# Will this change to a Trainium2 kernel pass its check?

The kernel runs 3 model parts in a row (tinyllama, hgrn, minicpm2) on the 8 cores of one Trainium2 chip. It is written with Tile and Bass and kept as a source tree under src/, which a build step joins into one file. The check builds it, runs it in the instruction-level simulator with the race detector on, and compares the outputs with a reference. The source before the change passes.

## The change

~~~diff
--- a/src/minicpm2/attention.py
+++ b/src/minicpm2/attention.py
@@ -1,17 +1,18 @@
 from src.common import softmax
 from src.common.types import BF16, P
 from src.minicpm2.config import E, G, HEADS, PAIRS, PAST, POS_TILES
-def scores(kit):
+def scores(kit, meanwhile):
     nc = kit.nc
     qb, kT = kit.kept.pop("m_qb"), kit.kept.pop("m_kT")
     s = kit.bank("wide", [HEADS, 1024])
     for lo, hi in ((0, 512), (512, PAST + 1)):
         for i in range(PAIRS):
-            done = nc.tensor.matmul(s[:, lo:hi], qb[:, i * HEADS : (i + 1) * HEADS], kT[:, i, lo:hi], start=i == 0, stop=i == PAIRS - 1)
+            nc.tensor.matmul(s[:, lo:hi], qb[:, i * HEADS : (i + 1) * HEADS], kT[:, i, lo:hi], start=i == 0, stop=i == PAIRS - 1)
     p, pT, top, total = (kit.take(f"m_{name}") for name in ("p", "pT", "top", "sum"))
     diag = kit.kept.pop("m_diag")
     softmax.exponentials(kit, s[:, 0 : PAST + 1], p[:], top[:], total[:])
     softmax.divide(kit, p[:], total[:])
+    meanwhile()
     ps = kit.bank("tr", [P, POS_TILES + 1, HEADS], dtype=BF16)
     for slot in range(POS_TILES + 1):
         j = slot % POS_TILES
@@ -19,7 +20,6 @@
     nc.vector.tensor_copy(pT[:, 0 : POS_TILES + 1, :], ps[:])
     nc.vector.tensor_mul(diag[:, 0, :], kit.consts.ident[0:HEADS, 0:HEADS], p[:, PAST : PAST + 1].to_broadcast([HEADS, HEADS]))
     kit.kept["m_weights"] = (pT, diag)
-    return done
 def mix(kit):
     nc = kit.nc
     pT, diag = kit.kept.pop("m_weights")
--- a/src/minicpm2/plan.py
+++ b/src/minicpm2/plan.py
@@ -10,8 +10,8 @@
     Buf("m_w_once", (P, KT, (G + 2) * E), BF16, "h_ffn", "h_close"),
     Buf("m_w_qkv", (P, KT, QKV), BF16, "h_close", "m_qkv"),
     Buf("m_w_o", (E, G, D), BF16, "h_ffn", "m_mix"),
-    *weights.bufs("m_w_gate", KT, HID, 1, "h_ffn", "m_ffn"),
-    *weights.bufs("m_w_up", KT, HID, 1, "h_ffn", "m_ffn"),
+    *weights.bufs("m_w_gate", KT, HID, 1, "m_qkv", "m_ffn"),
+    *weights.bufs("m_w_up", KT, HID, 1, "m_qkv", "m_ffn"),
     Buf("m_w_down", (P, HID_TILES, D), BF16, "m_qkv", "m_ffn"),
     Buf("m_rot", (P, P), BF16, "start", "m_qkv"),
     Buf("m_pick", (P, E), BF16, "start", "m_mix"),
--- a/src/schedule.py
+++ b/src/schedule.py
@@ -99,7 +99,7 @@
     h_enter.send_sums(kit, 1)
     mark, send_mix = project(kit, 1)
     send_mix()
-    push(m_qkv.loads(kit) + m_oproj.loads(kit) + m_ffn.loads(kit), after=mark)
+    push(m_qkv.loads(kit) + m_oproj.loads(kit), after=mark)
     for c in range(COUNT):
         h_oproj.run(kit, c)
     behind, ahead = (h_ffn.gate_up(kit, c) for c in range(COUNT))
@@ -126,15 +126,14 @@
     done = Outputs(kit)
     tok = done.turn(1, kit.kept["h_y"][1])
     mark = m_qkv.run(kit)
-    kit.stream.push(m_ffn.down_loads(kit), after=mark)
+    kit.stream.push(m_ffn.loads(kit) + m_ffn.down_loads(kit), after=mark)
     done.store(1, tok, kit.outs[1], after=mark)
-    m_attention.scores(kit)
+    m_attention.scores(kit, meanwhile=lambda: outputs.store_kept(kit, 0, kit.outs[0]))
     m_attention.mix(kit)
     m_oproj.run(kit, meanwhile=lambda: steps.run(rest))
     m_ffn.run(kit, meanwhile=lambda: last_stores(kit, done))
     m_close.run(kit)
 def last_stores(kit, done):
     done.store(0, done.turn(0, kit.kept["h_y"][0]), kit.outs[1])
-    for c in range(COUNT):
-        outputs.store_kept(kit, c, kit.outs[0])
+    outputs.store_kept(kit, 1, kit.outs[0])
 
~~~

## Review

The diff moves the pushes of m_ffn.loads from after the projection mark to after the m_qkv mark, and shortens two weight buffers' lifetimes in plan.py. This look at the hunk in src/schedule.py asks in which order pushes, stores and the steps stand around those two places.

~~~text
$ cat -n src/schedule.py | sed -n '80,145p'
80	    push(loads[4:] + t_ffn.down_loads(kit) + h_project.loads(kit) + h_oproj.loads(kit) + h_ffn.loads(kit), after=mark)
81	    steps.run(wave[1:])
82	    t_ffn.down(kit, 0)
83	def second_layer(kit):
84	    push = kit.stream.push
85	    wave = t_ffn.gate_up(kit, 1).wave_steps(4)
86	    steps.run(wave[:1])
87	    h_enter.fold_gain(kit)
88	    steps.run(wave[1:3])
89	    t_ffn.close(kit, 0)
90	    h_enter.send(kit, 0)
91	    steps.run(wave[3:])
92	    push(h_ffn.down_loads(kit))
93	    h_enter.send_sums(kit, 0)
94	    t_ffn.down(kit, 1)
95	    send_mix = project(kit, 0)[1]
96	    t_ffn.close(kit, 1)
97	    h_enter.send(kit, 1)
98	    send_mix()
99	    h_enter.send_sums(kit, 1)
100	    mark, send_mix = project(kit, 1)
101	    send_mix()
102	    push(m_qkv.loads(kit) + m_oproj.loads(kit) + m_ffn.loads(kit), after=mark)
103	    for c in range(COUNT):
104	        h_oproj.run(kit, c)
105	    behind, ahead = (h_ffn.gate_up(kit, c) for c in range(COUNT))
106	    behind.held = True
107	    up = ahead.steps()
108	    push(m_cache.value_loads(kit), after=up[0]())
109	    m_setup.blanks(kit)
110	    steps.run(up[1:])
111	    steps.run(behind.steps()[:2])
112	    rest = h_ffn.down(kit, 0).steps()
113	    steps.run(h_ffn.down(kit, 1).steps())
114	    with kit.tc.issue_after(m_qkv.enter(kit).ins):
115	        m_qkv.double(kit)
116	    steps.run(behind.steps()[2:])
117	    behind.send()
118	    return rest
119	def project(kit, c):
120	    groups = h_project.steps(kit, c)
121	    first = groups[0]()
122	    kept = outputs.keep(kit, c, kit.kept["h_in"][c][0])
123	    steps.run(groups[1:])
124	    return first, lambda: h_oproj.send(kit, c, after=kept)
125	def third_layer(kit, rest):
126	    done = Outputs(kit)
127	    tok = done.turn(1, kit.kept["h_y"][1])
128	    mark = m_qkv.run(kit)
129	    kit.stream.push(m_ffn.down_loads(kit), after=mark)
130	    done.store(1, tok, kit.outs[1], after=mark)
131	    m_attention.scores(kit)
132	    m_attention.mix(kit)
133	    m_oproj.run(kit, meanwhile=lambda: steps.run(rest))
134	    m_ffn.run(kit, meanwhile=lambda: last_stores(kit, done))
135	    m_close.run(kit)
136	def last_stores(kit, done):
137	    done.store(0, done.turn(0, kit.kept["h_y"][0]), kit.outs[1])
138	    for c in range(COUNT):
139	        outputs.store_kept(kit, c, kit.outs[0])
~~~

In this source before the change, line 102 pushes m_ffn.loads after the projection mark and line 129 pushes m_ffn.down_loads after the m_qkv mark; the diff joins the two pushes there. Open hazard: m_w_gate and m_w_up may land on bytes of buffers still live from m_qkv on. This look at the plan file as it stands before the change asks which stages and buffers share that span.

~~~text
$ cat -n src/minicpm2/plan.py | sed -n '1,60p'
1	from src.common import weights
2	from src.common.arena import Buf
3	from src.common.types import BF16, F32, P
4	from src.minicpm2.config import B, D, E, G, HEADS, HID, HID_TILES, KT, PAIRS, PAST, POS_TILES
5	ROW = PAST + 1
6	QKV = G * 2 * E + 2 * E + E
7	PLAN = [
8	    Buf("m_v_sb", (P, B, POS_TILES * E), BF16, "h_ffn", "m_attend"),
9	    Buf("m_kT", (P, PAIRS, ROW), BF16, "t_mix", "m_attend"),
10	    Buf("m_w_once", (P, KT, (G + 2) * E), BF16, "h_ffn", "h_close"),
11	    Buf("m_w_qkv", (P, KT, QKV), BF16, "h_close", "m_qkv"),
12	    Buf("m_w_o", (E, G, D), BF16, "h_ffn", "m_mix"),
13	    *weights.bufs("m_w_gate", KT, HID, 1, "h_ffn", "m_ffn"),
14	    *weights.bufs("m_w_up", KT, HID, 1, "h_ffn", "m_ffn"),
15	    Buf("m_w_down", (P, HID_TILES, D), BF16, "m_qkv", "m_ffn"),
16	    Buf("m_rot", (P, P), BF16, "start", "m_qkv"),
17	    Buf("m_pick", (P, E), BF16, "start", "m_mix"),
18	    Buf("m_spread", (B, HEADS), BF16, "start", "m_attend"),
19	    Buf("m_qb", (P, (PAIRS + 1) * HEADS), BF16, "h_ffn1", "m_attend"),
20	    Buf("m_x_own", (P, 2, B), BF16, "h_close", "m_qkv"),
21	    Buf("m_sq", (P, KT, B), BF16, "m_qkv", "m_ffn"),
22	    Buf("m_xg", (P, KT, B), BF16, "m_qkv", "m_qkv"),
23	    Buf("m_rstd_col", (B, 1), F32, "m_qkv", "m_qkv"),
24	    Buf("m_rstd_split", (B, 2, 1), BF16, "m_qkv", "m_qkv"),
25	    Buf("m_rstd", (P, B), F32, "m_qkv", "m_qkv"),
26	    Buf("m_raw", (P, G + 1, B), BF16, "m_qkv", "m_qkv"),
27	    Buf("m_v_new", (B, 2, E), BF16, "m_qkv", "m_attend"),
28	    Buf("m_v_rep", (HEADS, P), BF16, "m_qkv", "m_attend"),
29	    Buf("m_p", (HEADS, ROW), BF16, "m_attend", "m_attend"),
30	    Buf("m_top", (HEADS, 1), F32, "m_attend", "m_attend"),
31	    Buf("m_sum", (HEADS, 1), F32, "m_attend", "m_attend"),
32	    Buf("m_pT", (P, POS_TILES + 3, HEADS), BF16, "m_attend", "m_attend"),
33	    Buf("m_diag", (HEADS, 2, HEADS), BF16, "h_ffn1", "m_attend"),
34	    Buf("m_halves", (P, HEADS), BF16, "m_attend", "m_mix"),
35	    Buf("m_mix", (E, B, G), BF16, "m_mix", "m_mix"),
36	    Buf("m_part", (P, KT, B), BF16, "m_mix", "m_ffn"),
37	    Buf("m_x1", (P, KT, B), F32, "m_mix", "m_close"),
38	    Buf("m_gx", (P, KT, B), BF16, "m_ffn", "m_ffn"),
39	    Buf("m_sq2", (P, KT, B), BF16, "m_ffn", "m_ffn"),
40	    Buf("m_rstd2", (B, 1), F32, "m_ffn", "m_ffn"),
41	    Buf("m_rstd2_split", (B, 2, 1), BF16, "m_ffn", "m_ffn"),
42	    Buf("m_rstd_t", (P, B), F32, "m_ffn", "m_ffn"),
43	    Buf("m_both", (P, 2, HID_TILES, B), F32, "m_ffn", "m_ffn"),
44	    Buf("m_act", (P, HID_TILES, B), F32, "m_ffn", "m_ffn"),
45	    Buf("m_hid", (P, HID_TILES, B), BF16, "m_ffn", "m_ffn"),
46	    Buf("m_last", (P, KT, B), BF16, "m_ffn", "m_close"),
47	    Buf("m_y", (P, KT, B), BF16, "m_close", "end"),
48	    Buf("m_y_tok", (B, D), BF16, "m_close", "end"),
49	]
~~~

Line 11 keeps m_w_qkv from h_close to m_qkv; lines 22 to 26 list buffers live in m_qkv; the two weights would start in m_qkv. Line 2 imports Buf from src.common.arena. This look asks how that file turns first and last stages into offsets, and how it takes a tile.

~~~text
$ cat -n src/common/arena.py | sed -n '1,70p'
1	from dataclasses import dataclass
2	from concourse import mybir
3	from src.common.chunks import BLOCK, COUNT, H, fill
4	from src.common.epochs import INDEX
5	ALIGN = 64
6	LIMIT = 212_736
7	SMALL = 1024
8	SEED = 7
9	@dataclass(frozen=True)
10	class Buf:
11	    name: str
12	    shape: tuple
13	    dtype: object
14	    born: str
15	    dies: str
16	    @property
17	    def bytes(self):
18	        n = mybir.dt.size(self.dtype)
19	        for extent in self.shape[1:]:
20	            n *= extent
21	        return -(-n // ALIGN) * ALIGN
22	    def meets(self, other):
23	        return INDEX[self.born] <= INDEX[other.dies] and INDEX[other.born] <= INDEX[self.dies]
24	def each(name, shape, dtype, born, dies):
25	    return [Buf(f"{name}{c}", fill(shape, c), dtype, born, dies) for c in range(COUNT)]
26	def split_col(name, born, dies):
27	    out = each(name, (BLOCK, H), mybir.dt.float32, born, dies)
28	    return out + [Buf(f"{name}{c}_split", fill((BLOCK, 2, H), c), mybir.dt.bfloat16, born, dies) for c in range(COUNT)]
29	def fit(order):
30	    at, top, placed = {}, 0, []
31	    for b in order:
32	        spot = 0
33	        for lo, hi in sorted((at[p.name], at[p.name] + p.bytes) for p in placed if p.meets(b)):
34	            if spot + b.bytes <= lo:
35	                break
36	            spot = max(spot, hi)
37	        at[b.name] = spot
38	        top = max(top, spot + b.bytes)
39	        placed.append(b)
40	    return at, top
41	def pack(bufs, rounds=600):
42	    order = sorted(bufs, key=lambda b: (b.bytes < SMALL, INDEX[b.born] - INDEX[b.dies], -b.bytes))
43	    large = sum(b.bytes >= SMALL for b in bufs)
44	    at, top = fit(order)
45	    seed = SEED
46	    for _ in range(rounds):
47	        if top <= LIMIT:
48	            break
49	        seed = (seed * 1103515245 + 12345) % 2**31
50	        i, j = seed // 7 % large, seed // 7919 % large
51	        trial = list(order)
52	        trial.insert(j, trial.pop(i))
53	        found = fit(trial)
54	        if found[1] <= top:
55	            order, (at, top) = trial, found
56	    assert top <= LIMIT, f"the plan needs {top} bytes a partition"
57	    return at
58	class Arena:
59	    def __init__(self, pool, bufs):
60	        self.pool, self.bufs, self.at = pool, {b.name: b for b in bufs}, pack(bufs)
61	        assert len(self.bufs) == len(bufs), "two buffers of one name"
62	    def take(self, name):
63	        b = self.bufs.pop(name)
64	        return self.pool.tile(list(b.shape), b.dtype, name=name, offset=self.at[name])
65	    def again(self, name):
66	        b = self.bufs[name]
67	        return self.pool.tile(list(b.shape), b.dtype, name=name, offset=self.at[name])
68	    def take_chunks(self, name, count):
69	        return [self.take(f"{name}{i}") for i in range(count)]
~~~

Lines 22 to 23 count both end stages as live, and line 64 takes a tile at a fixed offset. Hazards now named: shared bytes of the weights, the release order of a store moved into scores, and queue order. This look follows store_kept from the diff: which tiles, queues and order does it use?

~~~text
$ cat -n src/common/outputs.py | sed -n '1,60p'
1	from src.common.arena import Buf, each
2	from src.common.chunks import BLOCK, BLOCKS, H, STARTS, T
3	from src.common.types import BF16, CORES, P
4	PLAN = [
5	    *each("y_tok", (BLOCK, H, 2 * P), BF16, "h_ffn1", "m_close"),
6	    *each("y_keep", (P, CORES, 2, T), BF16, "h_project", "m_ffn"),
7	    Buf("y_all", (BLOCK, max(BLOCKS), CORES * 2 * P), BF16, "h_close", "m_close"),
8	]
9	def keep(kit, c, y_all):
10	    tile = kit.kept[f"y_keep{c}"] = kit.take(f"y_keep{c}")
11	    return kit.nc.scalar.copy(tile[:], y_all)
12	def store_kept(kit, c, out):
13	    nc, y, tok = kit.nc, kit.kept.pop(f"y_keep{c}"), kit.arena.again("y_all")
14	    for i in range(BLOCKS[c]):
15	        for lo in range(0, CORES, 4):
16	            ps = kit.bank("tr", [BLOCK, 8, P], dtype=BF16)
17	            for r in range(lo, lo + 4):
18	                for j in range(2):
19	                    nc.tensor.transpose(ps[:, 2 * (r - lo) + j, :], y[:, r, j, i * BLOCK : (i + 1) * BLOCK], kit.consts.ident[:])
20	            nc.scalar.copy(tok[:, i, lo * 2 * P : (lo + 4) * 2 * P], ps[:].rearrange("p k f -> p (k f)"))
21	        row = STARTS[c] + i * BLOCK
22	        nc.sync.dma_start(out=out[row : row + BLOCK, :], in_=tok[:, i, :])
23	class Outputs:
24	    def __init__(self, kit):
25	        self.kit, self.places = kit, kit.boxes.outputs()
26	    def turn(self, c, y):
27	        nc = self.kit.nc
28	        tok = self.kit.take(f"y_tok{c}")
29	        ps = self.kit.bank("tr", [BLOCK, BLOCKS[c], 2, P], dtype=BF16)
30	        for i in range(BLOCKS[c]):
31	            for j in range(2):
32	                nc.tensor.transpose(ps[:, i, j, :], y[:, j, i * BLOCK : (i + 1) * BLOCK], self.kit.consts.ident[:])
33	        nc.scalar.copy(tok[:], ps[:].rearrange("p i j f -> p i (j f)"))
34	        return tok
35	    def store(self, c, tok, out, after=None):
36	        owners = out.shape[-1] // (2 * P)
37	        for i in range(BLOCKS[c]):
38	            got, lo = self.places.pop(0), STARTS[c] + i * BLOCK
39	            self.kit.line.gather(got, tok[:, i, :], "R p f -> S p R f", after)
40	            done = self.kit.nc.sync.dma_start(out=out[lo : lo + BLOCK, :].rearrange("p (r f) -> p r f", r=owners), in_=got[:, 0:owners, :])
41	        return done
~~~

Lines 5 to 7 and 13 show y_keep live h_project to m_ffn and y_all live h_close to m_close, so the earlier store is inside both spans; line 22 puts it on the sync queue. This look follows kit.stream.push: on which queues do loads run, and what does after order?

~~~text
$ cat -n src/common/stream.py | sed -n '1,60p'
1	from dataclasses import dataclass
2	from concourse import mybir
3	RING = 24
4	SYNC = mybir.DependencyInfo(mybir.DependencyClass.Sync, mybir.DependencyReason.DATA)
5	@dataclass(frozen=True)
6	class Load:
7	    tile: object
8	    moves: tuple
9	class Stream:
10	    def __init__(self, tc):
11	        self.tc, self.nc, self.turn = tc, tc.nc, 0
12	        self.ring = [tc.alloc_semaphore(f"stream{i}") for i in range(RING)]
13	    def push(self, loads, after=None):
14	        for load in loads:
15	            sem = self.ring[self.turn % RING]
16	            self.turn += 1
17	            with self.tc.tile_critical(name=f"load{self.turn}", done={(sem, 16 * len(load.moves)): [load.tile[:]]}) as section:
18	                for out, src in load.moves:
19	                    self.nc.sync.dma_start(out=out, in_=src).then_inc(sem, 16)
20	            if after is not None:
21	                self.tc.add_manual_dep(section, after.ins.name, SYNC, reason="leave the DMA engines to the exchange")
22	def strips(out, src, count):
23	    n = src.shape[-1] // count
24	    cut = [slice(i * n, (i + 1) * n) for i in range(count)]
25	    return tuple((out[:, :, c], src[:, :, c]) if len(src.shape) == 3 else (out[:, c], src[:, c]) for c in cut)
26	def whole(tile, src, count=1):
27	    return Load(tile, strips(tile[:], src, count))
~~~

Loads go on nc.sync in critical sections with 24 ring semaphores taken by turn, lines 3 and 15 to 21; moving loads renumbers turns, so a ring count hazard joins the list. This grep for tile_critical from line 17 asks where the library sets what done means when a semaphore is reused.

~~~text
$ grep -rnE 'def tile_critical|critical_done|done_sem|done: |done=|reuse.*semaphore|semaphore.*reuse' lib/concourse
(library or docs, not printed)
~~~

The grep pointed to lib/concourse/tile_rust.pyi lines 673 and 849 to 854 for the done argument of tile_critical. This read asks whether a reused ring semaphore must be drained before its next section.

~~~text
$ cat -n lib/concourse/tile_rust.pyi | sed -n '845,920p'
(library or docs, not printed)
~~~

Those stub lines give the signature and did not show whether a reused semaphore must be drained, so that question stays open. This grep in the pages for the done argument asks how a section's semaphore counts are read when used again.

~~~text
$ grep -rnE 'tile_critical|done=|add_manual_dep|issue_after' docs
(library or docs, not printed)
~~~

By docs/trainium-docs/programming-models/02-tile.md, each section counts its done values anew at entry, and sections may share a semaphore; the case of two in flight stays open here. Line 13 of src/common/outputs.py takes y_all again. This grep asks which h buffers reach m_qkv or later while rest still runs.

~~~text
$ grep -rnE 'y_all|def outputs|(Buf|each|bufs|split_col|whole)\(.*"(h_ffn1?|h_close|m_qkv|m_attend|m_mix)"\)|"h_close", "|INDEX|EPOCHS|def bank|tile_pool|"tr":|"h_close",$' src
src/minicpm2/plan.py:8:    Buf("m_v_sb", (P, B, POS_TILES * E), BF16, "h_ffn", "m_attend"),
src/minicpm2/plan.py:9:    Buf("m_kT", (P, PAIRS, ROW), BF16, "t_mix", "m_attend"),
src/minicpm2/plan.py:10:    Buf("m_w_once", (P, KT, (G + 2) * E), BF16, "h_ffn", "h_close"),
src/minicpm2/plan.py:11:    Buf("m_w_qkv", (P, KT, QKV), BF16, "h_close", "m_qkv"),
src/minicpm2/plan.py:12:    Buf("m_w_o", (E, G, D), BF16, "h_ffn", "m_mix"),
src/minicpm2/plan.py:16:    Buf("m_rot", (P, P), BF16, "start", "m_qkv"),
src/minicpm2/plan.py:17:    Buf("m_pick", (P, E), BF16, "start", "m_mix"),
src/minicpm2/plan.py:18:    Buf("m_spread", (B, HEADS), BF16, "start", "m_attend"),
src/minicpm2/plan.py:19:    Buf("m_qb", (P, (PAIRS + 1) * HEADS), BF16, "h_ffn1", "m_attend"),
src/minicpm2/plan.py:20:    Buf("m_x_own", (P, 2, B), BF16, "h_close", "m_qkv"),
src/minicpm2/plan.py:22:    Buf("m_xg", (P, KT, B), BF16, "m_qkv", "m_qkv"),
src/minicpm2/plan.py:23:    Buf("m_rstd_col", (B, 1), F32, "m_qkv", "m_qkv"),
src/minicpm2/plan.py:24:    Buf("m_rstd_split", (B, 2, 1), BF16, "m_qkv", "m_qkv"),
src/minicpm2/plan.py:25:    Buf("m_rstd", (P, B), F32, "m_qkv", "m_qkv"),
src/minicpm2/plan.py:26:    Buf("m_raw", (P, G + 1, B), BF16, "m_qkv", "m_qkv"),
src/minicpm2/plan.py:27:    Buf("m_v_new", (B, 2, E), BF16, "m_qkv", "m_attend"),
src/minicpm2/plan.py:28:    Buf("m_v_rep", (HEADS, P), BF16, "m_qkv", "m_attend"),
src/minicpm2/plan.py:29:    Buf("m_p", (HEADS, ROW), BF16, "m_attend", "m_attend"),
src/minicpm2/plan.py:30:    Buf("m_top", (HEADS, 1), F32, "m_attend", "m_attend"),
src/minicpm2/plan.py:31:    Buf("m_sum", (HEADS, 1), F32, "m_attend", "m_attend"),
src/minicpm2/plan.py:32:    Buf("m_pT", (P, POS_TILES + 3, HEADS), BF16, "m_attend", "m_attend"),
src/minicpm2/plan.py:33:    Buf("m_diag", (HEADS, 2, HEADS), BF16, "h_ffn1", "m_attend"),
src/minicpm2/plan.py:34:    Buf("m_halves", (P, HEADS), BF16, "m_attend", "m_mix"),
src/minicpm2/plan.py:35:    Buf("m_mix", (E, B, G), BF16, "m_mix", "m_mix"),
src/common/kit.py:30:    def bank(self, ring, shape, **kw):
src/common/outputs.py:7:    Buf("y_all", (BLOCK, max(BLOCKS), CORES * 2 * P), BF16, "h_close", "m_close"),
src/common/outputs.py:9:def keep(kit, c, y_all):
src/common/outputs.py:11:    return kit.nc.scalar.copy(tile[:], y_all)
src/common/outputs.py:13:    nc, y, tok = kit.nc, kit.kept.pop(f"y_keep{c}"), kit.arena.again("y_all")
src/common/arena.py:4:from src.common.epochs import INDEX
src/common/arena.py:23:        return INDEX[self.born] <= INDEX[other.dies] and INDEX[other.born] <= INDEX[self.dies]
src/common/arena.py:42:    order = sorted(bufs, key=lambda b: (b.bytes < SMALL, INDEX[b.born] - INDEX[b.dies], -b.bytes))
src/common/banks.py:3:RINGS = {"acc": (0, 1, 2, 3, 4, 5), "wide": (0, 2, 4), "tr": (6, 7)}
src/common/epochs.py:15:    "h_close",
src/common/epochs.py:23:INDEX = {name: i for i, name in enumerate(ORDER)}
src/common/consts.py:8:    Buf("turn", (P, P), BF16, "start", "m_attend"),
src/common/boxes.py:29:    def outputs(self):
src/hgrn/project.py:16:    gy_all, ss_all = kit.kept["h_in"][c]
src/hgrn/project.py:23:        out += [lambda m=m, i=i: group(kit, m, i, gy_all, factors, banks) for i in (2, 1, 0)]
src/hgrn/project.py:26:def group(kit, m, i, gy_all, factors, banks):
(57 lines in all)
~~~

src/common/banks.py line 3 keeps tr on banks 6 and 7, apart from wide; the cut list did not show how far the h buffers reach. Since rest, the down of chunk 0, runs inside m_oproj at line 133, this grep asks which hgrn buffers end when, against an earlier y_all and weights born in m_qkv.

~~~text
$ grep -rnE '(Buf|each|bufs|split_col)\(.*"(h_ffn1?|h_down[a-z0-9]*|h_close|h_out|m_[a-z0-9]+|end)"|def (down|send|close|gate_up)|kept(\.pop\(|\[)f?"h_(act|hid|y|w|x|res)' src/hgrn
src/hgrn/project.py:7:    kit.kept["h_w_yuf"] = w = Weights(kit, "h_w_yuf", KT, 1)
src/hgrn/project.py:27:    w = kit.kept["h_w_yuf"]
src/hgrn/plan.py:9:    Buf("h_w_o", (CT, 2 * CORES, OWN), BF16, "t_attend", "h_ffn"),
src/hgrn/plan.py:10:    *weights.bufs("h_w_gate", KT, HID, 1, "t_attend", "h_ffn1"),
src/hgrn/plan.py:11:    *weights.bufs("h_w_up", KT, HID, 1, "t_attend", "h_ffn1"),
src/hgrn/plan.py:12:    *weights.bufs("h_w_down", CORES * len(HID_TILES), OWN, 1, "t_wave3", "m_mix"),
src/hgrn/plan.py:21:    *each("h_x1", (P, 2, T), F32, "h_mix", "m_mix"),
src/hgrn/plan.py:22:    *each("h_sq", (P, 2, T), BF16, "h_mix", "h_ffn"),
src/hgrn/plan.py:23:    *each("h_gx", (P, 2, T), BF16, "h_mix", "h_ffn1"),
src/hgrn/plan.py:24:    *each("h_ss", (1, 2, T), BF16, "h_mix", "h_ffn1"),
src/hgrn/plan.py:25:    *split_col("h_rstd_col", "h_ffn", "h_ffn1"),
src/hgrn/plan.py:26:    *each("h_rstd", (P, T), F32, "h_ffn", "h_ffn1"),
src/hgrn/plan.py:27:    *each("h_hid", (P, len(HID_TILES), T), BF16, "h_ffn", "h_close"),
src/hgrn/plan.py:28:    *each("h_y", (P, 2, T), BF16, "h_ffn", "m_close"),
src/hgrn/enter.py:6:    w, gain = kit.kept["h_w_yuf"].tiles[0], kit.vectors.cols_of("h_g_a", KT)
src/hgrn/enter.py:9:def send(kit, c):
src/hgrn/enter.py:15:def send_sums(kit, c):
src/hgrn/ffn.py:7:    kit.kept["h_w_gu"] = pair = [Weights(kit, f"h_w_{name}", KT, 1) for name in ("gate", "up")]
src/hgrn/ffn.py:9:def down_loads(kit):
src/hgrn/ffn.py:11:    kit.kept["h_w_down"] = Weights(kit, "h_w_down", CORES * len(HID_TILES), 1, [tile])
src/hgrn/ffn.py:13:def gate_up(kit, c):
src/hgrn/ffn.py:18:    return glu.GateUp(kit, feed, kit.kept["h_w_gu"], HID_TILES, factors, hid, box(kit, c))
src/hgrn/ffn.py:21:def down(kit, c):
src/hgrn/ffn.py:24:    return glu.Down(kit, box(kit, c), kit.kept["h_w_down"], HID_TILES, kit.kept["h_x1"][c][:], y[:])
src/hgrn/oproj.py:9:    kit.kept["h_w_o"] = w = kit.take("h_w_o")
src/hgrn/oproj.py:12:def send(kit, c, after):
src/hgrn/oproj.py:18:    w, mix, y = kit.kept["h_w_o"], kit.kept["h_mix_all"][c], kit.kept["t_y"][c]
~~~

Lines 12 and 21 of src/hgrn/plan.py keep h_w_down and h_x1 to m_mix, so what rest reads there stays apart from y_all and the weights; h_hid ends at h_close and may share bytes with the weights. This look at src/common/boxes.py, line 29, asks where exchange boxes lie and until when.

~~~text
$ cat -n src/common/boxes.py | sed -n '1,50p'
1	from src.common.arena import Buf, each
2	from src.common.chunks import BLOCK, COUNT, STARTS, T, TOKENS, WIDTHS
3	from src.common.types import BF16, CORES, P
4	HID_TILES = 4
5	PLAN = [
6	    *[b for i in range(2) for b in each(f"box{i}", (P, CORES, 2, T), BF16, "start", "end")],
7	    *[b for i in range(2) for b in each(f"row_box{i}", (CORES, 2, T), BF16, "start", "end")],
8	    Buf("hid_box", (P, CORES * HID_TILES * TOKENS), BF16, "start", "end"),
9	]
10	class Boxes:
11	    def __init__(self, arena):
12	        self.wide = [[arena.take(f"box{i}{c}") for i in range(2)] for c in range(COUNT)]
13	        self.rows = [[arena.take(f"row_box{i}{c}") for i in range(2)] for c in range(COUNT)]
14	        self.hid = arena.take("hid_box")
15	        self.turn, self.row_turn = [0] * COUNT, [0] * COUNT
16	    def all(self):
17	        pairs = [box for kind in (self.wide, self.rows) for pair in kind for box in pair]
18	        return [box[:] for box in (*pairs, self.hid)]
19	    def next(self, c, width=None, parts=2):
20	        box = self.wide[c][self.turn[c] % 2]
21	        self.turn[c] += 1
22	        width = width or WIDTHS[c]
23	        flat = box[:].rearrange("p r j t -> p (r j t)")
24	        return flat[:, 0 : CORES * parts * width].rearrange("p (r j t) -> p r j t", r=CORES, j=parts)
25	    def next_row(self, c):
26	        box = self.rows[c][self.row_turn[c] % 2]
27	        self.row_turn[c] += 1
28	        return box[:]
29	    def outputs(self):
30	        flat = self.hidden(COUNT - 1)[0:BLOCK].rearrange("p r i t -> p (r i t)")
31	        n = CORES * 2 * P
32	        spare = self.wide[COUNT - 1][self.turn[COUNT - 1] % 2]
33	        places = [flat[:, i : i + n] for i in range(0, flat.shape[1], n)] + [spare[0:BLOCK].rearrange("p r j t -> p (r j t)")]
34	        return [x.rearrange("p (r f) -> p r f", r=CORES) for x in places]
35	    def spare(self, c):
36	        n = CORES * 2
37	        return self.hid[:, n * STARTS[c] : n * (STARTS[c] + WIDTHS[c])].rearrange("p (r j t) -> p r j t", r=CORES, j=2)
38	    def hidden(self, c):
39	        n = CORES * HID_TILES
40	        return self.hid[:, n * STARTS[c] : n * (STARTS[c] + WIDTHS[c])].rearrange("p (r i t) -> p r i t", r=CORES, i=HID_TILES)
~~~

Lines 6 to 8 keep every listed box from start to end, so the arena overlays none of them. Still open: h_hid, dead after h_close, may be read by the send at src/schedule.py line 117 while a weight load writes there. This grep asks how gather is tracked in the shared code.

~~~text
$ grep -rnE 'def gather|done=|local_sem|remote_sem|tile_critical|add_manual_dep|issue_after|wait_ge|line\.gather|"h_[a-z0-9]+",$|"m_[a-z0-9]+",$|def tile|def bank|synchronizes' src/common
src/common/kit.py:30:    def bank(self, ring, shape, **kw):
src/common/outputs.py:39:            self.kit.line.gather(got, tok[:, i, :], "R p f -> S p R f", after)
src/common/stream.py:17:            with self.tc.tile_critical(name=f"load{self.turn}", done={(sem, 16 * len(load.moves)): [load.tile[:]]}) as section:
src/common/stream.py:21:                self.tc.add_manual_dep(section, after.ins.name, SYNC, reason="leave the DMA engines to the exchange")
src/common/epochs.py:11:    "h_project",
src/common/epochs.py:12:    "h_mix",
src/common/epochs.py:13:    "h_ffn",
src/common/epochs.py:14:    "h_ffn1",
src/common/epochs.py:15:    "h_close",
src/common/epochs.py:16:    "m_qkv",
src/common/epochs.py:17:    "m_attend",
src/common/epochs.py:18:    "m_mix",
src/common/epochs.py:19:    "m_ffn",
src/common/epochs.py:20:    "m_close",
src/common/exchange.py:12:            self.cc.wait_entry_barrier(synchronizes=boxes)
src/common/exchange.py:14:    def gather(self, dst, src, pattern=SPREAD, after=None):
src/common/exchange.py:20:        inc = self.cc.remote_dma_broadcast_einops(dst, src, remote_sem=sem, **form)
src/common/exchange.py:22:            self.tc.add_manual_dep(self.cc.last_trigger.ins, after.ins.name, SYNC, reason="leave the DMA engines to the others")
src/common/glu.py:34:    def tile(self, i):
src/common/glu.py:48:            self.kit.line.gather(self.box[:, :, i : i + 2, :], self.hid[:, i : i + 2, :])
src/common/pipeline.py:15:        with self.tc.tile_critical(name=name, done=done):
src/common/pipeline.py:19:                    nc.tensor.wait_ge(emptied, (i - BANKS) // 2 + 1)
src/common/pipeline.py:25:                    nc.scalar.wait_ge(self.filled, i + 1)
src/common/pipeline.py:28:                    nc.vector.wait_ge(self.filled, i + 1)
~~~

The grep showed gather as a remote broadcast at src/common/exchange.py line 20 with no local_sem in the shared code, but not how the library tracks its local read; that and the packing stay open. The question for the check is whether the changed kernel runs clean and matches the reference.

## Verdict

1. The change starts m_w_gate and m_w_up at m_qkv, pushes their loads after the m_qkv mark, and moves store_kept(0) into scores. 2. Memory: arena lines 22-23 keep tiles apart when their inclusive spans meet. m_w_qkv ends at m_qkv, h_w_down and h_x1 at m_mix, so the weights avoid them although rest runs in m_oproj; the exchange boxes in boxes.py lines 6-8 span start to end. 3. Early store: y_keep spans h_project to m_ffn and y_all h_close to m_close, so m_attend is inside both. The second y_all tile has the same offset; its wait for the first store's DMA likely comes from the tile pool. 4. PSUM: banks.py gives tr banks 6 and 7 and wide banks 0, 2 and 4, so the store's transposes do not meet s. 5. Stream: renumbered turns reuse 24 semaphores; done values count from section entry and sections may share one. Two in flight was not closed by a line. 6. Queue: loads and the store both go on sync; the loads are pushed with a dependency on the mark, while store_kept names none; no backward wait was seen, though the scheduler was not read. 7. Weighs most: h_hid ends at h_close and a weight may take its bytes while behind's send reads it; the gather has no local_sem in src/common, so Tile likely orders it. This is open, as is the packing within 212,736 bytes. Both likely come out well: passes.

Forecast: passes.

## The check

~~~text
tile_stack_tinyllama_hgrn_minicpm2.py: 47 modules, 1581 lines
Relative error of output 0 in the simulator: 4.787e-03
Relative error of output 1 in the simulator: 6.377e-03
Relative error of output 2 in the simulator: 6.126e-03
1 passed
~~~

## What the pass rests on

The changed kernel passed with relative errors of 4.787e-03, 6.377e-03 and 6.126e-03. The candidate guard is the place of the m_ffn.loads push, behind m_qkv.run, which matches the birth at m_qkv. This look at src/hgrn/plan.py, printed in part by the earlier grep, asks which h buffers end before m_qkv and with what shapes.

~~~text
$ cat -n src/hgrn/plan.py | sed -n '1,40p'
1	from src.common import weights
2	from src.common.arena import Buf, each, split_col
3	from src.common.chunks import T, WIDEST
4	from src.common.types import BF16, CORES, F32, P
5	from src.hgrn.config import CH, CT, HID, HID_TILES, KT, OWN, PAD
6	SCRATCH = ("pre", "keep", "lose")
7	PLAN = [
8	    *weights.bufs("h_w_yuf", KT, 3 * CH + PAD, 1, "t_attend", "h_mix"),
9	    Buf("h_w_o", (CT, 2 * CORES, OWN), BF16, "t_attend", "h_ffn"),
10	    *weights.bufs("h_w_gate", KT, HID, 1, "t_attend", "h_ffn1"),
11	    *weights.bufs("h_w_up", KT, HID, 1, "t_attend", "h_ffn1"),
12	    *weights.bufs("h_w_down", CORES * len(HID_TILES), OWN, 1, "t_wave3", "m_mix"),
13	    Buf("h_half_bias", (CT, 2), F32, "start", "h_mix"),
14	    *each("h_sq0", (P, 2, T), BF16, "t_wave0", "h_mix"),
15	    *each("h_ss0", (1, 2, T), BF16, "t_wave0", "h_mix"),
16	    *split_col("h_rstd0_col", "h_project", "h_mix"),
17	    *each("h_rstd0", (P, T), F32, "h_project", "h_mix"),
18	    *[Buf(f"h_{name}{m}", (CT, 3 if name == "pre" else 1, WIDEST), F32, "h_project", "h_mix") for m in range(2) for name in SCRATCH],
19	    *[b for m in range(2) for b in each(f"h_trail{m}_", (CT, 1, T), F32, "h_project", "h_mix")],
20	    *each("h_mixT", (CT, 2, T), BF16, "h_project", "h_mix"),
21	    *each("h_x1", (P, 2, T), F32, "h_mix", "m_mix"),
22	    *each("h_sq", (P, 2, T), BF16, "h_mix", "h_ffn"),
23	    *each("h_gx", (P, 2, T), BF16, "h_mix", "h_ffn1"),
24	    *each("h_ss", (1, 2, T), BF16, "h_mix", "h_ffn1"),
25	    *split_col("h_rstd_col", "h_ffn", "h_ffn1"),
26	    *each("h_rstd", (P, T), F32, "h_ffn", "h_ffn1"),
27	    *each("h_hid", (P, len(HID_TILES), T), BF16, "h_ffn", "h_close"),
28	    *each("h_y", (P, 2, T), BF16, "h_ffn", "m_close"),
29	]
~~~

The same guard needs sizes to tell whether the weights share bytes with an h tile still in use when an early push takes them. This grep asks for the constants E, KT and HID behind the shapes in the two plans.

~~~text
$ grep -rnE '^(E|G|D|KT|HID|HEADS|PAIRS|PAST|POS_TILES|B|T|TOKENS|OWN|CT|CORES|P|HID_TILES|WIDTHS|STARTS|BLOCKS?|COUNT|H|[A-Z_, ]+) ?=|def bufs|Buf\(f' src
src/minicpm2/config.py:2:B = 24
src/minicpm2/config.py:3:PAIRS = 12
src/minicpm2/config.py:4:D = 1536
src/minicpm2/config.py:5:KT = 12
src/minicpm2/config.py:6:G = 3
src/minicpm2/config.py:7:E = 64
src/minicpm2/config.py:8:PAST = 640
src/minicpm2/config.py:9:POS_TILES = 5
src/minicpm2/config.py:10:HEADS = B * G
src/minicpm2/config.py:11:HID = 480
src/minicpm2/config.py:12:HID_TILES = 4
src/minicpm2/config.py:13:SCALE = 0.125
src/minicpm2/config.py:14:DEPTH = 0.194
src/minicpm2/config.py:15:OWNERS = 6
src/minicpm2/config.py:16:SHARDS = {
src/minicpm2/plan.py:5:ROW = PAST + 1
src/minicpm2/plan.py:6:QKV = G * 2 * E + 2 * E + E
src/minicpm2/plan.py:7:PLAN = [
src/minicpm2/ffn.py:7:STARTS = [*range(0, (HID_TILES - 1) * P, P), HID - P]
src/minicpm2/ffn.py:8:SKIP = (HID_TILES - 1) * P - STARTS[-1]
src/minicpm2/cache.py:4:LOADS = 4
src/minicpm2/qkv.py:8:Q, K = G * 2 * E, 2 * E
src/common/outputs.py:4:PLAN = [
src/common/arena.py:5:ALIGN = 64
src/common/arena.py:6:LIMIT = 212_736
src/common/arena.py:7:SMALL = 1024
src/common/arena.py:8:SEED = 7
src/common/arena.py:25:    return [Buf(f"{name}{c}", fill(shape, c), dtype, born, dies) for c in range(COUNT)]
src/common/arena.py:28:    return out + [Buf(f"{name}{c}_split", fill((BLOCK, 2, H), c), mybir.dt.bfloat16, born, dies) for c in range(COUNT)]
src/common/banks.py:2:BANK_BYTES = 2048
src/common/banks.py:3:RINGS = {"acc": (0, 1, 2, 3, 4, 5), "wide": (0, 2, 4), "tr": (6, 7)}
src/common/stream.py:3:RING = 24
src/common/stream.py:4:SYNC = mybir.DependencyInfo(mybir.DependencyClass.Sync, mybir.DependencyReason.DATA)
src/common/epochs.py:1:ORDER = (
src/common/epochs.py:23:INDEX = {name: i for i, name in enumerate(ORDER)}
src/common/consts.py:4:MASKED = -1.0e30
src/common/consts.py:5:PLAN = [
src/common/chunks.py:1:TOKENS = 384
src/common/chunks.py:2:WIDTHS = (256, 128)
src/common/chunks.py:3:STARTS = (0, 256)
(108 lines in all)
~~~

E is 64, KT 12 and HID 480 in src/minicpm2/config.py, so src/minicpm2/plan.py lines 13 and 14 ask KT times HID times 2, 11520 bytes, if weights.bufs keeps one tile. This grep in the pages asks what the library does when a tile with a fixed offset overlaps one still in use.

~~~text
$ grep -rnE 'offset=|tile slot|released? (tile|slot)|overlap(s|ping)? .*tile' docs/trainium-docs/programming-models/02-tile.md
(library or docs, not printed)
~~~

An early push might just run later; no certain failure was shown. The moved store also needs y_keep, a copy of an exchange box taken in keep. This grep asks which exchanges take the boxes again between h_in and m_attend.

~~~text
$ grep -rnE 'boxes\.|\.next\(|\.next_row\(|\.spare\(|\.hidden\(|"h_in"|"h_mix_all"|y_keep|store_kept|outputs\.keep' src
src/minicpm2/ffn.py:46:    last, got = kit.take("m_last"), kit.boxes.next(0, B, KT)
src/minicpm2/cache.py:9:    kit.kept["m_k_sb"] = keys = kit.boxes.hid[:, 0 : B * n].rearrange("p (b n) -> p b n", n=n)
src/minicpm2/cache.py:11:    return [Load(kit.boxes.hid, tuple((keys[:, i : i + step], src[:, i : i + step]) for i in range(0, B, step)))]
src/minicpm2/qkv.py:23:    x = kit.boxes.next(COUNT - 1, B)
src/minicpm2/oproj.py:10:    w, mix, part, got = kit.kept.pop("m_w_o"), kit.take("m_mix"), kit.take("m_part"), kit.boxes.next(0, B, KT)
src/schedule.py:33:    plan = [*consts.PLAN, *workspace.PLAN, *boxes.PLAN, *outputs.PLAN, *t_plan.PLAN, *h_plan.PLAN, *m_plan.PLAN]
src/schedule.py:36:        mail = boxes.Boxes(arena)
src/schedule.py:122:    kept = outputs.keep(kit, c, kit.kept["h_in"][c][0])
src/schedule.py:131:    m_attention.scores(kit, meanwhile=lambda: outputs.store_kept(kit, 0, kit.outs[0]))
src/schedule.py:138:    outputs.store_kept(kit, 1, kit.outs[0])
src/common/outputs.py:6:    *each("y_keep", (P, CORES, 2, T), BF16, "h_project", "m_ffn"),
src/common/outputs.py:10:    tile = kit.kept[f"y_keep{c}"] = kit.take(f"y_keep{c}")
src/common/outputs.py:12:def store_kept(kit, c, out):
src/common/outputs.py:13:    nc, y, tok = kit.nc, kit.kept.pop(f"y_keep{c}"), kit.arena.again("y_all")
src/common/outputs.py:25:        self.kit, self.places = kit, kit.boxes.outputs()
src/common/boxes.py:30:        flat = self.hidden(COUNT - 1)[0:BLOCK].rearrange("p r i t -> p (r i t)")
src/common/glu.py:66:    kit.pipeline.run(name, groups, [P, 2, hid.shape[-1]], [hid, *w_down.tiles], kit.boxes.hid)
src/tinyllama/ffn.py:24:    part, got = kit.boxes.spare(c), kit.boxes.next(c)
src/tinyllama/oproj.py:15:    got = kit.boxes.next(c)
src/tinyllama/oproj.py:33:    gx_all, ss_all = kit.boxes.next(c), kit.boxes.next_row(c)
src/hgrn/project.py:16:    gy_all, ss_all = kit.kept["h_in"][c]
src/hgrn/enter.py:12:    y_all = kit.boxes.next(c)
src/hgrn/enter.py:18:    ss_all = kit.boxes.next_row(c)
src/hgrn/enter.py:20:    kit.kept.setdefault("h_in", []).append((y_all, ss_all))
src/hgrn/ffn.py:20:    return kit.boxes.hidden(c)
src/hgrn/oproj.py:13:    got = kit.boxes.next(c)[0:CT]
src/hgrn/oproj.py:15:    kit.kept.setdefault("h_mix_all", []).append(got)
src/hgrn/oproj.py:18:    w, mix, y = kit.kept["h_w_o"], kit.kept["h_mix_all"][c], kit.kept["t_y"][c]
src/hgrn/oproj.py:28:    gx_all, ss_all = kit.boxes.next(c), kit.boxes.next_row(c)
~~~

That list puts chunk 0 through box takes at src/hgrn/enter.py line 12, then src/hgrn/oproj.py lines 13 and 28; with two boxes in turn, line 28 lands on the box of h_in. This read asks whether the exchange there really fills that box before the store in scores.

~~~text
$ cat -n src/hgrn/oproj.py | sed -n '7,50p'
7	from src.hgrn.config import CT, D, OWN
8	def loads(kit):
9	    kit.kept["h_w_o"] = w = kit.take("h_w_o")
10	    src = kit.ins["hgrn_w_o"][:, kit.own_clipped(OWN, D)]
11	    return [Load(w, ((w[:], rows(src, CT)),))]
12	def send(kit, c, after):
13	    got = kit.boxes.next(c)[0:CT]
14	    kit.line.gather(got, kit.kept["h_mixT"][c][:], after=after)
15	    kit.kept.setdefault("h_mix_all", []).append(got)
16	def run(kit, c):
17	    nc = kit.nc
18	    w, mix, y = kit.kept["h_w_o"], kit.kept["h_mix_all"][c], kit.kept["t_y"][c]
19	    t = mix.shape[-1]
20	    ps = kit.bank("acc", [P, 2, t])
21	    x1, sq, gx, ss = (kit.take(f"h_{name}{c}") for name in ("x1", "sq", "gx", "ss"))
22	    for j in range(2):
23	        accumulate(nc, ps[:, j, :], [(w[:, 2 * r + i, j * P : (j + 1) * P], mix[:, r, i, :]) for r in range(CORES) for i in range(2)])
24	    for j in range(2):
25	        nc.vector.scalar_tensor_tensor(x1[:, j, :], ps[:, j, :], kit.vectors.col("h_b_o", j), y[:, j, :], ALU.add, ALU.add)
26	        nc.vector.tensor_scalar_mul(gx[:, j, :], x1[:, j, :], kit.vectors.col("h_g_m", j))
27	    nc.scalar.activation(sq[:], x1[:], ACT.Square)
28	    gx_all, ss_all = kit.boxes.next(c), kit.boxes.next_row(c)
29	    kit.line.gather(gx_all, gx[:])
30	    norms.square_sums(kit, [sq[:, j, :] for j in range(2)], ss[:])
31	    kit.line.gather(ss_all, ss[:], ROWS)
32	    kit.kept.setdefault("h_x1", []).append(x1)
33	    kit.kept.setdefault("h_feed", []).append((gx_all, ss_all))
~~~

Lines 28 and 29 of src/hgrn/oproj.py show gx gathered into the next box of chunk c, which for chunk 0 is two takes after src/hgrn/enter.py line 12, so the box of h_in is refilled. The question is whether a store reading that box without its copy would give wrong values in output 0.

The store moved into scores is safe because keep copies the h_in box of chunk 0 into y_keep0, a tile live from h_project to m_ffn. boxes.next alternates two boxes: src/hgrn/enter.py line 12 takes one, src/hgrn/oproj.py line 13 the other, and line 28 the first again, for gx. The patch leaves the copy and its order in place but hands chunk 0's store the box itself. At m_attend that box likely holds gx, so the rows of chunk 0 in output 0 should fail as wrong values, with no wait lost and no race expected.

~~~diff
--- a/src/common/outputs.py
+++ b/src/common/outputs.py
@@ -7,7 +7,8 @@
     Buf("y_all", (BLOCK, max(BLOCKS), CORES * 2 * P), BF16, "h_close", "m_close"),
 ]
 def keep(kit, c, y_all):
-    tile = kit.kept[f"y_keep{c}"] = kit.take(f"y_keep{c}")
+    tile = kit.take(f"y_keep{c}")
+    kit.kept[f"y_keep{c}"] = tile if c else y_all
     return kit.nc.scalar.copy(tile[:], y_all)
 def store_kept(kit, c, out):
     nc, y, tok = kit.nc, kit.kept.pop(f"y_keep{c}"), kit.arena.again("y_all")
~~~

Wrong values: the build and the run should finish without a race or a deadlock, and the comparison should fail on output 0, whose first 256 rows likely hold gx in place of the kept tokens; outputs 1 and 2 should stay within tolerance.

~~~text
tile_stack_tinyllama_hgrn_minicpm2.py: 47 modules, 1582 lines
Relative error of output 0 in the simulator: 3.856e-01
Relative error of output 1 in the simulator: 6.377e-03
Relative error of output 2 in the simulator: 6.126e-03
E   AssertionError: relative error 3.855636e-01 > 2e-2 in output 0
E   assert 0.3855636062445175 < 0.02
1 failed
~~~

## Why

In src/common/outputs.py, keep copies the h_in box of chunk 0 into y_keep0, which the plan holds from h_project to m_ffn, and the store moved into scores reads that tile. The copy was there before the change. Boxes.next alternates two boxes per chunk, and src/hgrn/oproj.py lines 28 and 29 take the h_in box again and gather gx into it. The changed kernel passed with an error of 4.787e-03 in output 0; handing chunk 0's store the box raised it to 3.856e-01, while outputs 1 and 2 kept their errors. The runs do not isolate the later weight loads, the shortened spans of m_w_gate and m_w_up, or the packing. In these runs, chunk 0's store held when it read the y_keep0 copy and failed when it read the box taken again for gx.

Read before the verdict: src/schedule.py:80-145, src/minicpm2/plan.py:1-60, src/common/arena.py:1-70, src/common/outputs.py:1-60, src/common/stream.py:1-60, lib/concourse/tile_rust.pyi:845-920, src/common/boxes.py:1-50.
